# Will this change to a Trainium2 kernel pass its check?

The kernel runs 3 model parts in a row (falcon, hunyuan, whisper) on the 8 cores of one Trainium2 chip. It is written with Tile and Bass and kept as a source tree under src/, which a build step joins into one file. The check builds it, runs it in the instruction-level simulator with the race detector on, and compares the outputs with a reference. The source before the change passes.

## The change

~~~diff
--- a/src/common/consts.py
+++ b/src/common/consts.py
@@ -1,5 +1,8 @@
 from src.common.types import ALU, BF, F32
 NEG = -1.0e30
+ONES = 1.0019378662109375
+def fill(engine, tile, value):
+    engine.memset(tile.bitcast(F32), ONES if value else 0.0)
 class Consts:
     def __init__(self, env, span):
         nc = env.nc
--- a/src/falcon/alibi.py
+++ b/src/falcon/alibi.py
@@ -1,9 +1,7 @@
+from src.common.consts import fill
 from src.common.order import behind
 from src.common.types import ACTF, BF, F32
 from src.falcon.config import E, HEADS, K_AUG, T, V_W
-ONES = 1.0019378662109375
-def fill(engine, tile, value):
-    engine.memset(tile.bitcast(F32), ONES if value else 0.0)
 def constant_rows(env, plan):
     fill(env.nc.vector, plan.k[E:K_AUG, :, :], 0)
     fill(env.nc.vector, plan.k[E:E + 2, :, :], 1)
--- a/src/hunyuan/cross.py
+++ b/src/hunyuan/cross.py
@@ -25,10 +25,10 @@
             if half:
                 env.stream.done(names[k])
         head_norm(env, qn[:, 8 * half:8 * half + 8, :], [dense.ps[n][:] for n in (2 * half, 2 * half + 1)], 4, E, EPS, span.sub(3328), "h_cq")
-    for half in range(2):
-        env.fill(2.5)
+    def turn(half):
         h = slice(8 * half, 8 * half + 8)
         turn_all(env, q_t[:, h, :], qn[:, h, :].rearrange("p h e -> p (h e)"), OWN, E, 8, turn_banks[half:half + 1], scale=gain)
+    return turn
 class Attend:
     def __init__(self, env, q_t, k_all, v_all, mix, span):
         self.env, self.q_t, self.k_all, self.v_all, self.mix = env, q_t, k_all, v_all, mix
--- a/src/hunyuan/stages.py
+++ b/src/hunyuan/stages.py
@@ -4,6 +4,7 @@
 from src.common.norms import inv_sqrt, norm_turn, normalize
 from src.common.order import merge, run
 from src.common.owners import BLOCKS, MORE, NEXT, rows_in_order
+from src.common.consts import fill
 from src.common.turn import turn_all
 from src.common.types import ALU, BF, F32
 from src.common.vectors import Columns, row, rows_of
@@ -63,15 +64,18 @@
                 yield lambda: ex.gather(mine[:], "R p k t -> S p k R t")
         norm_turn(env, mine, x, EPS, self.mod[1], self.mod[0], temp, "h_n1", (0, 1), 6.0, opened)
         env.stream.hold(self.h[:])
+    def make_room(self):
+        env, span = self.env, self.map.qkv.again()
+        self.q, self.k = (env.tile(n, [128, MINE, T], BF, span) for n in ("h_q", "h_k"))
+        self.v = env.tile("h_v", [128, TILES, MINE, V_W], BF, span)
+        self.mix_at = span
+        fill(env.nc.gpsimd, self.q[64:128, :, :], 0)
+        fill(env.nc.gpsimd, self.k[64:128, :, :], 0)
+        fill(env.nc.gpsimd, self.k[M_ROW:M_ROW + 2, :, :], 1)
+        env.nc.gpsimd.memset(self.v[:, :, :, E:V_W], 1.0)
     def projections(self, between):
-        env, nc, span = self.env, self.env.nc, self.map.qkv.again()
-        q, k = (env.tile(n, [128, MINE, T], BF, span) for n in ("h_q", "h_k"))
-        v = env.tile("h_v", [128, TILES, MINE, V_W], BF, span)
-        self.mix = env.tile("h_mix", [OWN, 8, MINE, E], BF, span)
-        nc.gpsimd.memset(q[64:128, :, :], 0.0)
-        nc.gpsimd.memset(k[64:128, :, :], 0.0)
-        nc.gpsimd.memset(k[M_ROW:M_ROW + 2, :, :], 1.0)
-        nc.gpsimd.memset(v[:, :, :, E:V_W], 1.0)
+        env, q, k, v = self.env, self.q, self.k, self.v
+        self.mix = env.tile("h_mix", [OWN, 8, MINE, E], BF, self.mix_at)
         project = qkv.Project(env, self.h, self.rows[0], (self.gain["qn"], self.gain["kn"]), q, k, v, self.map.exps)
         ps = project.multiply(0, (0, 1, 2, 3), 4)
         for pair in range(qkv.PAIRS):
@@ -98,10 +102,11 @@
                 run(att.pending)
                 ex.all_to_all(att.rows[:, :, head, :])
         run(att.row_max(0, (0, 2)))
-        env.fill(1.5)
+        second = att.row_max(1, (0,))
+        for _ in range(3):
+            next(second)
         att.max_rows(0, 6)
-        env.fill(1.0)
-        merge(att.head(0, (2,), (4, 5)), att.row_max(1, (0,)), 1)
+        merge(att.head(0, (2,), (4, 5)), second)
         att.max_rows(1, 6)
         close(0)
         run(att.head(1, (0, 2), (4, 5)))
@@ -139,10 +144,13 @@
         for i, (k0, count) in enumerate(((0, 4), (4, 4), (8, 3))):
             env.filler.warm(1.0)
             turn_all(env, x_t[:, k0:k0 + count, :], self.xb[:, 128 * k0:], OWN, 128, count, (4 + i % 2,))
-        cross.queries(env, x_t, b_cq, self.gain["cqn"], q_t, temp.again(), (0, 1, 2, 3), (4, 5))
-        att = cross.Attend(env, q_t, self.k_all, self.v_all, mix, temp.again())
+        turn = cross.queries(env, x_t, b_cq, self.gain["cqn"], q_t, temp.sub(13 * 1024), (0, 1, 2, 3), (4, 5))
+        att = cross.Attend(env, q_t, self.k_all, self.v_all, mix, self.map.attend)
         flat, done = mix[:].rearrange("p h e -> p (h e)"), 0
+        turn(0)
         att.scores(0, 0)
+        env.fill(2.0)
+        turn(1)
         for g in range(HEADS // 4):
             if g + 1 < HEADS // 4:
                 att.scores(g + 1, 2 * ((g + 1) % 2))
--- a/src/sbuf_map.py
+++ b/src/sbuf_map.py
@@ -29,6 +29,7 @@
         self.tail = at(work.end - 12288, 12288, "rows and first norm")
         self.cross = at(p0, 3 * quarter, "cross attention")
         assert self.b_down.end <= self.tail.start
+        self.attend = Span(self.pads.start + 10496, 15 * 1024)
         self.audio = at(w, SMALL + HALL - 2560, "cross keys and values")
         self.audio_w = at(w + SMALL + HALL, 8192, "w_ck"), at(work.end - 8192, 8192, "w_cv")
         self.frames_t = self.audio.end, self.qkv.start + 11008
--- a/src/schedule.py
+++ b/src/schedule.py
@@ -38,6 +38,7 @@
         env.filler.finish()
         hunyuan.send_before()
     falcon.up({1: send_before, 3: lambda: hunyuan.modulation(6)})
+    hunyuan.make_room()
     falcon.down_first(sbuf_map.hand.again())
     whisper.fetch_vectors()
     hunyuan.attention_input(falcon.y[0:OWN, 0:D])
~~~

## Review

The change puts cross attention tiles at pads.start + 10496. Which spans does sbuf_map.py give qkv, pads and attend's neighbours?

~~~text
$ cat -n src/sbuf_map.py | sed -n '1,70p'
1	from src.common.arena import Span
2	from src.falcon.ffn import RECVS, SENDS, SLOT
3	TOTAL = 212736
4	CONST, RING, HAND, KEEP = 2560, 57 * 1024, 5632, 27 * 1024
5	SMALL, ATT = 10 * 1024, 25088
6	HALL = 16896
7	X1 = 8192
8	class SbufMap:
9	    def __init__(self):
10	        span = Span(0, TOTAL, "sbuf")
11	        self.const, self.ring = span.sub(CONST, "constants"), span.sub(RING, "ring")
12	        self.hand = span.sub(HAND, "hand-over")
13	        self.keep = span.sub(KEEP, "kept")
14	        self.work = work = span.sub(span.left, "work")
15	        w, rest = work.start, work.start + SMALL + ATT
16	        assert ATT == HALL + X1
17	        def at(start, size, name):
18	            assert start + size <= work.end, name
19	            return Span(start, size, name)
20	        self.hall = at(w + SMALL, HALL, "h of all tokens")
21	        self.late_x = at(rest, 16384, "x1, xb and rows")
22	        p0 = rest + 16384
23	        quarter = (SENDS + RECVS) * SLOT // 4
24	        self.exps = at(p0, quarter, "P of head 0"), at(p0 + 2 * quarter, quarter, "P of head 1")
25	        self.pads = at(p0 + quarter, quarter, "self attention")
26	        self.mem = at(p0 + 3 * quarter, quarter, "audio frames")
27	        self.qkv = at(p0 + 4 * quarter, 14592, "q, k, v and mix")
28	        self.b_down = at(self.qkv.end, 3072, "row of w_down")
29	        self.tail = at(work.end - 12288, 12288, "rows and first norm")
30	        self.cross = at(p0, 3 * quarter, "cross attention")
31	        assert self.b_down.end <= self.tail.start
32	        self.audio = at(w, SMALL + HALL - 2560, "cross keys and values")
33	        self.audio_w = at(w + SMALL + HALL, 8192, "w_ck"), at(work.end - 8192, 8192, "w_cv")
34	        self.frames_t = self.audio.end, self.qkv.start + 11008
35	        self.next = at(p0, 10752, "rows for the next layer")
36	        self.more = at(p0 + 10752, HALL, "the other rows, gathered")
37	        self.more_hid = at(self.audio.end, 2560 + 8192, "hidden of the other rows")
38	        self.small3 = at(self.keep.start + 1024, 8192 + 5760, "third layer's small tiles")
39	        self.rows3 = at(self.mem.start, quarter, "third layer's rows")
40	        self.temp3 = self.tail
~~~

The map places qkv at p0 + 4 * quarter, pads at p0 + quarter and mem at p0 + 3 * quarter. The hazards are the attend tiles against temp and mem. What are SENDS, RECVS and SLOT?

~~~text
$ cat -n src/falcon/ffn.py | sed -n '1,80p'
1	from src.common import ffn
2	from src.common.ffn import lagged, until_sent
3	from src.common.owners import OWN2, REST
4	from src.common.types import ACTF, ALU
5	from src.falcon.config import KD, MH, NEXT_M, PIECE
6	FIRST = ((0, 3), (3, 3), (6, 3), (9, 2))
7	LATER = ((NEXT_M, 3), (NEXT_M + 3, 2))
8	SLOT, SENDS, RECVS = 3 * OWN2 * 8 * 2, 4, 4
9	def up(env, cols, h, hid_tile, first, banks):
10	    weights = [env.stream.take(f"f_wup{k}") for k in range(0, KD, 4)]
11	    tile, bias = cols
12	    hid = hid_tile[:, :, first:first + 8 * PIECE]
13	    def steps(m):
14	        return [(weights[k // 4][:, k % 4, 128 * m:128 * m + 128], h[:, :, k, :]) for k in range(KD)]
15	    def gelu(m, ps):
16	        return env.nc.scalar.activation(hid[:, m, :], ps[:].rearrange("p r t -> p (r t)"), ACTF.Gelu_apprx_tanh, bias=bias[:, m:m + 1])
17	    env.pipeline.run("f_up_ps", MH, [128, 8, PIECE], banks, steps, gelu, [h, *weights], [hid_tile, tile])
18	def piece(hid, at, q):
19	    return (hid, lambda send, j: send[:, :, j, at:at + PIECE * q].rearrange("p r (q t) -> p q r t", q=q),
20	            lambda ps: ps.rearrange("p (q r t) -> p q r t", q=q, t=PIECE))
21	class Down:
22	    def __init__(self, env, b_down, x1, y, hid_x, hid_y, hid_b, send_at, recv_at):
23	        self.env, self.x1, self.y = env, x1, y
24	        self.sums = ffn.Sums(env, lambda m, c: env.stream.take(f"f_wdn{m // 2 * 2}")[:, m % 2, c], MH, b_down, send_at, recv_at)
25	        self.reads = [hid_x, hid_y] + [env.stream.take(f"f_wdn{m}") for m in range(0, MH, 2)]
26	        self.next, self.rest = [piece(hid_x, 0, 2), piece(hid_y, 2 * PIECE, 1)], [piece(hid_b, 0, 1)]
27	    def run(self, pieces, m0, count, rows, *how, early=False):
28	        def close(ps, c):
29	            self.env.nc.vector.tensor_tensor(self.y[rows, c], ps, self.x1[rows, c], ALU.add)
30	        return self.sums.run(pieces, m0, count, rows, close, *how, early=early)
31	    def first(self, *how):
32	        self.sums.dense = self.reads
33	        gens = [self.run(self.next, m0, count, slice(0, OWN2), *how, early=True) for m0, count in FIRST]
34	        def before_last():
35	            self.sums.dense = ()
36	            self.env.fill(7.0)
37	        yield from lagged(gens, 2, before_last)
38	    def later(self, *how):
39	        gens = [self.run(self.next, m0, count, slice(0, OWN2), *how) for m0, count in LATER]
40	        gens += [self.run(self.rest, m0, 8, slice(OWN2, OWN2 + REST), *how) for m0 in (0, 8)]
41	        return Later(gens)
42	class Later:
43	    def __init__(self, gens):
44	        self.gens = gens
45	    def products(self):
46	        for gen in self.gens:
47	            yield from until_sent(gen)
48	    def sums(self, which):
49	        for gen in self.gens[which]:
50	            yield from gen
~~~

What is the order of the phases in src/schedule.py?

~~~text
$ cat -n src/schedule.py | sed -n '1,80p'
1	from src.common.arena import Arena
2	from src.common.consts import Consts
3	from src.common.env import Env
4	from src.common.evac import Evac
5	from src.common.exchange import Exchange
6	from src.common.order import Fill
7	from src.common.pipeline import Pipeline
8	from src.common.stream import Stream
9	from src.common.types import BF, ENG
10	from src.falcon import plan as falcon_plan
11	from src.falcon.stages import Falcon
12	from src.hunyuan import plan as hunyuan_plan
13	from src.hunyuan.config import D, OWN
14	from src.hunyuan.stages import Hunyuan
15	from src.sbuf_map import SbufMap
16	from src.whisper import plan as whisper_plan
17	from src.whisper.config import D as WD, T as WT
18	from src.whisper.stages import Whisper
19	def run(tc, ins, outs):
20	    pools = tc.sbuf_pool(name="sbuf", bufs=1), tc.psum_pool(name="psum", bufs=1)
21	    with pools[0] as sbuf, pools[1] as psum, tc.manual_schedule(engines={ENG.SP, ENG.PE, ENG.Pool}):
22	        env, sbuf_map = Env(tc, ins, outs, Arena(sbuf, psum)), SbufMap()
23	        env.consts = Consts(env, sbuf_map.const)
24	        env.exchange, env.evac, env.filler = Exchange(env), Evac(env), Fill(env)
25	        env.stream, env.pipeline = Stream(env, sbuf_map.ring), Pipeline(env)
26	        ffn = falcon_plan.ffn_loads(ins)
27	        env.stream.plan(falcon_plan.qkv_loads(ins) + falcon_plan.out_loads(ins) + ffn[:3] + ffn[4:-1])
28	        env.stream.plan(hunyuan_plan.loads(ins) + whisper_plan.loads(ins))
29	        layers(env, sbuf_map)
30	def layers(env, sbuf_map):
31	    falcon, hunyuan, whisper = Falcon(env, sbuf_map), Hunyuan(env, sbuf_map), Whisper(env, sbuf_map)
32	    falcon.projections()
33	    falcon.attention(hunyuan.fetch)
34	    env.filler.add(hunyuan.before(sbuf_map.hall.again(), (6, 7)))
35	    falcon.output()
36	    falcon.send()
37	    def send_before():
38	        env.filler.finish()
39	        hunyuan.send_before()
40	    falcon.up({1: send_before, 3: lambda: hunyuan.modulation(6)})
41	    falcon.down_first(sbuf_map.hand.again())
42	    whisper.fetch_vectors()
43	    hunyuan.attention_input(falcon.y[0:OWN, 0:D])
44	    env.filler.finish()
45	    hunyuan.projections(falcon.sum_columns)
46	    env.filler.add(falcon.close())
47	    hunyuan.attention(whisper)
48	    hunyuan.cross_attention()
49	    whisper.fetch_rows()
50	    hunyuan.norm3()
51	    x_at = sbuf_map.hand.start + D * 2
52	    x = env.tile("w_x", [WT, WD], BF, x_at)
53	    more = hunyuan.feed_next(x[:])
54	    def close():
55	        env.filler.finish()
56	        hunyuan.store()
57	    whisper.run(x, x_at, more, falcon.store, close)
~~~

The sbuf_map.py lines left open which tiles lie in the spans. What does the attention and cross_attention code place in pads, temp and late_x?

~~~text
$ cat -n src/hunyuan/stages.py | sed -n '80,159p'
80	                ps = project.multiply(pair + 1, (0, 1, 2, 3), 4)
81	            else:
82	                env.stream.done("h_wqkv")
83	                env.fill(3.0)
84	            if pair == 0:
85	                between()
86	            else:
87	                env.fill(2.0)
88	            project.turn(pair, n, (5, 6))
89	        self.att = SelfAttention(env, q, k, v, self.map.pads.again(), self.map.exps)
90	    def attention(self, whisper):
91	        env, nc, att, mix, span = self.env, self.env.nc, self.att, self.mix, self.map.late_x.again()
92	        self.x1, self.xb_at = env.tile("h_x1", [OWN, D], F32, span), span.take(D * 2)
93	        self.xb = env.tile("h_xb", [OWN, D], BF, self.xb_at)
94	        b_cq, b_co = (row(env, f"h_b{n}", env.ins[f"hunyuan_b_{n}"], span) for n in ("cq", "co"))
95	        self.late_rows = b_cq, b_co, row(env, "h_bdown", env.ins["hunyuan_b_down"], self.map.b_down.again())
96	        def close(head):
97	            with env.exchange.open(mix[:, :, head, :]) as ex:
98	                run(att.pending)
99	                ex.all_to_all(att.rows[:, :, head, :])
100	        run(att.row_max(0, (0, 2)))
101	        env.fill(1.5)
102	        att.max_rows(0, 6)
103	        env.fill(1.0)
104	        merge(att.head(0, (2,), (4, 5)), att.row_max(1, (0,)), 1)
105	        att.max_rows(1, 6)
106	        close(0)
107	        run(att.head(1, (0, 2), (4, 5)))
108	        env.fill(0.5)
109	        close(1)
110	        env.filler.finish()
111	        flat, mix_t = mix[:].rearrange("p r h e -> p (r h e)"), env.tile("h_mixt", [128, KD, OWN], BF, self.map.exps[1].start)
112	        temp = env.tile("h_gated", [OWN, D], F32, self.map.exps[0].start)
113	        env.filler.warm(4.5)
114	        for i, (k0, count) in enumerate(((0, 4), (4, 4), (8, 3))):
115	            turn_all(env, mix_t[:, k0:k0 + count, :], flat[:, 128 * k0:], OWN, 128, count, (4 + i % 2,))
116	        def take(n, ps):
117	            at, width = BLOCKS3[n]
118	            c = slice(at, at + width)
119	            nc.vector.tensor_tensor(temp[:, c], ps, self.gates[0][:, c], ALU.mult)
120	            nc.vector.tensor_tensor(self.xb[:, c], temp[:, c], self.x[:, c], ALU.add)
121	            nc.gpsimd.tensor_tensor(self.x1[:, c], temp[:, c], self.x[:, c], ALU.add)
122	        names = [f"h_wo{k}" for k in range(KD)]
123	        cross.output(env, mix_t, lambda k: env.stream.take(names[k])[:, 0, :], self.rows[1], names, take, (0, 1, 2), f"h_wcq{KD - 1}")
124	        whisper.make_room()
125	        whisper.fetch()
126	        env.stream.pump()
127	        env.filler.add(whisper.before((6, 7)))
128	    def cross_attention(self):
129	        env, nc = self.env, self.env.nc
130	        span = self.map.cross.again()
131	        env.stream.side(self.w_up0, self.map.qkv.start)
132	        b_cq, b_co, self.b_down = self.late_rows
133	        x_t, mix_t = (env.tile(n, [128, KD, OWN], BF, span) for n in ("h_xt", "h_mixt"))
134	        q_t = env.tile("h_cq", [128, HEADS, OWN], BF, span)
135	        nc.gpsimd.memset(q_t[64:128, :, :], 0.0)
136	        mix = env.tile("h_cmix", [OWN, HEADS, E], BF, span)
137	        self.stats = env.tile("h_n3_st", [OWN, 3, 6], F32, span)
138	        temp = span.sub(15 * 1024)
139	        for i, (k0, count) in enumerate(((0, 4), (4, 4), (8, 3))):
140	            env.filler.warm(1.0)
141	            turn_all(env, x_t[:, k0:k0 + count, :], self.xb[:, 128 * k0:], OWN, 128, count, (4 + i % 2,))
142	        cross.queries(env, x_t, b_cq, self.gain["cqn"], q_t, temp.again(), (0, 1, 2, 3), (4, 5))
143	        att = cross.Attend(env, q_t, self.k_all, self.v_all, mix, temp.again())
144	        flat, done = mix[:].rearrange("p h e -> p (h e)"), 0
145	        att.scores(0, 0)
146	        for g in range(HEADS // 4):
147	            if g + 1 < HEADS // 4:
148	                att.scores(g + 1, 2 * ((g + 1) % 2))
149	            env.fill(1.5)
150	            att.sums(g, 4, 5)
151	            upto = (g + 1) * N4 // 128
152	            turn_all(env, mix_t[:, done:upto, :], flat[:, 128 * done:], OWN, 128, upto - done, (4,))
153	            done = upto
154	        def take(n, ps):
155	            at, width = BLOCKS3[n]
156	            c = slice(at, at + width)
157	            nc.vector.tensor_tensor(self.x1[:, c], ps, self.x1[:, c], ALU.add)
158	            nc.vector.bn_stats(self.stats[:, n, :], self.x1[:, c])
159	        names = [f"h_wco{k}" for k in range(KD)]
~~~

The stages.py lines read so far do not show all the tiles of cross attention. In src/hunyuan/cross.py, which tiles do queries and Attend allocate, with what sizes, from which span?

~~~text
$ cat -n src/hunyuan/cross.py | sed -n '1,80p'
1	from src.common.norms import head_norm
2	from src.common.order import run
3	from src.common.softmax import weigh
4	from src.common.turn import turn_all
5	from src.common.types import ACTF, ALU, AX, BF, F32
6	from src.common.vectors import add_row
7	from src.hunyuan.config import BLOCKS3, D, E, EPS, HEADS, KD, MEM, N4, OWN, V_W
8	class Dense:
9	    def __init__(self, env, weight, bias, blocks, banks):
10	        self.env, self.weight, self.blocks = env, weight, blocks
11	        self.ps = [env.bank("h_y_ps", [OWN, width], F32, b) for b, (_, width) in zip(banks, blocks)]
12	        for ps, (at, width) in zip(self.ps, blocks):
13	            add_row(env, ps[:], bias[:, at:at + width], OWN)
14	    def add(self, n, k, lhs, stop):
15	        at, width = self.blocks[n]
16	        self.env.nc.tensor.matmul(self.ps[n][:], lhs, self.weight(k)[:, at:at + width], start=False, stop=stop)
17	def queries(env, x_t, bias, gain, q_t, span, banks, turn_banks):
18	    names = [f"h_wcq{k}" for k in range(KD)]
19	    dense = Dense(env, lambda k: env.stream.take(names[k])[:, 0, :], bias, [(N4 * n, N4) for n in range(4)], banks)
20	    qn = env.tile("h_cqn", [OWN, HEADS, E], BF, span)
21	    for half in range(2):
22	        for k in range(KD):
23	            for n in (2 * half, 2 * half + 1):
24	                dense.add(n, k, x_t[:, k, :], k == KD - 1)
25	            if half:
26	                env.stream.done(names[k])
27	        head_norm(env, qn[:, 8 * half:8 * half + 8, :], [dense.ps[n][:] for n in (2 * half, 2 * half + 1)], 4, E, EPS, span.sub(3328), "h_cq")
28	    for half in range(2):
29	        env.fill(2.5)
30	        h = slice(8 * half, 8 * half + 8)
31	        turn_all(env, q_t[:, h, :], qn[:, h, :].rearrange("p h e -> p (h e)"), OWN, E, 8, turn_banks[half:half + 1], scale=gain)
32	class Attend:
33	    def __init__(self, env, q_t, k_all, v_all, mix, span):
34	        self.env, self.q_t, self.k_all, self.v_all, self.mix = env, q_t, k_all, v_all, mix
35	        self.low, self.inv = (env.tile(n, [OWN, HEADS], F32, span) for n in ("h_clow", "h_cinv"))
36	        self.p = env.tile("h_cp", [OWN, HEADS, MEM], BF, span)
37	        self.p_t = env.tile("h_cpt", [128, HEADS, 2, OWN], BF, span)
38	    def scores(self, g, bank):
39	        env, nc = self.env, self.env.nc
40	        ps = env.bank("h_cs_ps", [OWN, 4, MEM], F32, bank)
41	        for i in range(4):
42	            h = 4 * g + i
43	            nc.tensor.matmul(ps[:, i, :], self.q_t[:, h, :], self.k_all[:, h // 2, h % 2, :], start=True, stop=True)
44	        nc.vector.tensor_reduce(self.low[:, 4 * g:4 * g + 4], ps[:], AX.X, ALU.max, negate=True)
45	        for i in range(4):
46	            h = 4 * g + i
47	            nc.scalar.activation(self.p[:, h, :], ps[:, i, :], ACTF.Exp, bias=self.low[:, h:h + 1])
48	    def sums(self, g, turn_bank, out_bank):
49	        env, h = self.env, slice(4 * g, 4 * g + 4)
50	        turn_all(env, self.p_t[:, h, :, :].rearrange("p h j t -> p (h j) t"), self.p[:, h, :].rearrange("p h r -> p (h r)"), OWN, 128, 8, [turn_bank])
51	        run(weigh(env, lambda h: [((j, h), self.p_t[:, h, j, :]) for j in range(2)],
52	                  lambda jh: self.v_all[:, jh[1] // 2, jh[0], jh[1] % 2, 0:E + 1], h, E, self.mix[:, h, :], self.inv[:, h], out_bank))
53	def output(env, mix_t, weight, bias, names, take, banks, last=None):
54	    dense = Dense(env, weight, bias, BLOCKS3, banks)
55	    early = KD - 3
56	    for k in range(early):
57	        for n in range(3):
58	            dense.add(n, k, mix_t[:, k, :], False)
59	        env.stream.done(names[k], last=last)
60	    for n in range(3):
61	        for k in range(early, KD):
62	            dense.add(n, k, mix_t[:, k, :], k == KD - 1)
63	        take(n, dense.ps[n][:])
64	    env.stream.done(*names[early:], last=last)
65	    assert HEADS * E == D
~~~

With OWN2 from owners.py, whose value is still to print, attend could reach the mem span of audio frames, which stages.py lines 124 to 127 fetch beforehand. In src/whisper/stages.py, where are the frames placed and who reads them?

~~~text
$ cat -n src/whisper/stages.py | sed -n '1,80p'
1	from src.common.arena import Span
2	from src.common.norms import norm_turn
3	from src.common.types import BF, F32
4	from src.common.vectors import Columns, row, rows_of
5	from src.whisper import cross, cross_kv, ffn, plan, self_attn, wide
6	from src.whisper.config import D, E, EPS, G, HALF, HEADS, KD, R_TILES, SCALE, T, V_W
7	class Whisper:
8	    def __init__(self, env, sbuf_map):
9	        self.env, self.map = env, sbuf_map
10	    def make_room(self):
11	        env = self.env
12	        self.keep = self.map.audio.again()
13	        self.k_t = env.tile("w_ck_t", [128, 2, HEADS, HALF], BF, self.keep)
14	        self.v = env.tile("w_cv", [128, R_TILES, HEADS, V_W], BF, self.keep)
15	    def fetch_vectors(self):
16	        env, ins, temp = self.env, self.env.ins, Span(self.map.hand.start + 4096, 1536)
17	        vec = [(n, ins[f"whisper_{n}"], 128) for n in ("g_a", "b_a", "g_c", "b_c", "g_m", "b_m")]
18	        cb = ins["whisper_b_ck"]
19	        self.vec = [Columns(env, "w_vec", vec, temp), Columns(env, "w_bck2", [("b", cb[0:256], 128)], temp),
20	                    Columns(env, "w_bck1", [("b", cb[256:G], 64)], temp)]
21	        self.b_cv = row(env, "w_bcv", ins["whisper_b_cv"], temp)
22	    def fetch(self):
23	        for load, span in zip(plan.loads_before(self.env.ins), self.map.audio_w):
24	            self.env.stream.side(load, span.start)
25	        mem = self.map.mem.start
26	        self.mem_at, self.mems = (mem, mem + 2560, mem + 5120), {}
27	        for j in range(3):
28	            cross_kv.fetch(self.env, self.mems, j, self.mem_at)
29	        cross_kv.constant_rows(self.env, self.k_t)
30	    def before(self, banks):
31	        env = self.env
32	        self.cols, two, one = (v.turn(self.keep, banks[0]) for v in self.vec)
33	        b_ck = env.tile("w_bck", [128, 3], F32, self.keep)
34	        env.nc.vector.tensor_copy(b_ck[:, 0:2], two["b"])
35	        env.nc.vector.tensor_copy(b_ck[:, 2:3], one["b"])
36	        yield from cross_kv.run(env, self.mems, self.b_cv, b_ck[:], self.k_t, self.v, self.mem_at, self.map.frames_t, banks)
37	    def fetch_rows(self):
38	        env, ins, keep = self.env, self.env.ins, self.map.small3.again()
39	        bias = rows_of(env, "w_bqkv", [ins[f"whisper_b_{n}"] for n in "qkv"], keep)
40	        self.rows = [bias] + [row(env, f"w_b{n}", ins[f"whisper_b_{n}"], keep) for n in ("o", "cq", "co", "up", "down")]
41	        self.small = keep
42	    def run(self, x, y_at, more, quiet, close):
43	        env, nc, cols = self.env, self.env.nc, self.cols
44	        bias, b_o, b_cq, b_co, b_up, b_down = self.rows
45	        keep, temp = self.small, self.map.temp3
46	        x1 = env.tile("w_x1", [T, D], F32, self.map.rows3.start)
47	        q_t, k_t = (env.tile(n, [128, HEADS, T], BF, keep) for n in ("w_q", "w_k"))
48	        v = env.tile("w_v", [T, HEADS, V_W], BF, keep)
49	        mix = env.tile("w_mix", [T, HEADS, E], BF, keep)
50	        h = env.tile("w_h", [128, KD, T], BF, keep)
51	        nc.gpsimd.memset(v[:], 1.0)
52	        norm_turn(env, h, x, EPS, cols["g_a"], cols["b_a"], temp.again(), "w_n", (4, 5), 9.0)
53	        env.filler.finish()
54	        cross_kv.swap(env, self.k_t, self.v)
55	        env.filler.add(more)
56	        names = ["w_wqkv0", f"w_wqkv{KD // 2}"]
57	        ps = self_attn.project(env, h, [env.stream.take(n) for n in names], bias, 3, (0, 1, 2))
58	        env.stream.done(*names)
59	        t = temp.again()
60	        self_attn.to_rows(env, q_t, ps[0], SCALE, t, 3)
61	        self_attn.to_rows(env, k_t, ps[1], 1.0, t, 4)
62	        env.evac.copy(v[:, :, 0:E], ps[2][:].rearrange("p (h e) -> p h e", h=HEADS))
63	        env.fill(0.5)
64	        self_attn.attend(env, q_t, k_t, v, mix, t, (5, 3, 4))
65	        t = temp.again()
66	        every = wide.gather_mix(env, mix, t, 4)
67	        env.fill(6.0)
68	        wide.project(env, "o", every, b_o, x, x1, t, 0)
69	        norm_turn(env, h, x1[:], EPS, cols["g_c"], cols["b_c"], temp.again(), "w_n", (4, 5), 11.0)
70	        t = temp.again()
71	        q_t = env.tile("w_cq", [128, HEADS, T], BF, t)
72	        nc.gpsimd.memset(q_t[E:128, :, :], 0.0)
73	        ps = self_attn.project(env, h, [env.stream.take("w_wcq")], b_cq, 1, (0,))
74	        env.stream.done("w_wcq")
75	        env.fill(1.0)
76	        self_attn.to_rows(env, q_t, ps[0], SCALE, t, 4)
77	        env.fill(1.0)
78	        quiet()
79	        cross.attend(env, q_t, self.k_t, self.v, mix, t, (0, 2), 4, (0, 1), 5)
80	        t = temp.again()
~~~

MEM, HEADS and E for Hunyuan are not shown yet. What are these values in src/hunyuan/config.py?

~~~text
$ cat -n src/hunyuan/config.py | sed -n '1,25p'
1	from src.common.owners import OWN2
2	T, D, HID = 768, 1408, 6144
3	OWN, TILES = OWN2, 6
4	HEADS, E = 16, 88
5	MINE = 2
6	KD, MH = D // 128, HID // 8 // 128
7	MEM, MEM_D = 256, 1024
8	KM = MEM_D // 128
9	EPS = 1e-6
10	SCALE = 0.106600358
11	ROOT = float(E) ** 0.5
12	N4 = D // 4
13	BLOCKS3 = ((0, 512), (512, 512), (1024, 384))
14	CHUNKS = ((0, 3), (3, 3), (6, 3), (9, 2))
15	M_ROW = 96
16	V_W = E + 2
~~~

The value of OWN2 is not shown yet. In src/common/owners.py, what are NEXT, MORE and so OWN2, and thus SLOT and quarter?

~~~text
$ cat -n src/common/owners.py | sed -n '1,20p'
1	NEXT, MORE, REST = 12, 84, 32
2	OWN2 = NEXT + MORE
3	BLOCKS = ((0, NEXT, 0), (NEXT, MORE, 8 * NEXT), (OWN2, REST, 8 * OWN2))
4	def owner_major(tokens_view, first, n):
5	    return tokens_view[:, first:first + 8 * n].rearrange("p (s t) -> p s t", t=n)
6	def rows_in_order(dram, row, n, first, width):
7	    return lambda out: (out[first:first + 8 * n, 0:width].rearrange("(r t) c -> r t c", t=n), dram[:, row:row + n, 0:width])
~~~

OWN2 is 12 + 84 = 96, SLOT 4608, quarter 9216 and p0 145920, so mem starts at 173568. Attend at 165632 takes 64 + 64 + 8192 + 6144 bytes and ends at 180096, inside mem at 173568, 176128 and 178688. When does src/whisper/cross_kv.py read and refetch those frames?

~~~text
$ cat -n src/whisper/cross_kv.py | sed -n '1,80p'
1	from src.common.turn import turn_all
2	from src.common.types import BF, F32
3	from src.common.vectors import add_row
4	from src.whisper.config import CHUNKS, D, E, G, HALF, HEADS, KD, R_TILES, V_W
5	def constant_rows(env, k_t):
6	    c, n = env.consts, 2 * HEADS * HALF
7	    flat = k_t[:].rearrange("p s h r -> p (s h r)")
8	    zeros = c.idle[E:128, :].unsqueeze(1).broadcast_to([128 - E, n // 256, 256])
9	    env.stream.load(flat[E:128, :].rearrange("p (a b) -> p a b", b=256), zeros)
10	    ones = c.ones[E:E + 2, :].unsqueeze(1).broadcast_to([2, n // 128, 128])
11	    env.stream.load(flat[E:E + 2, :].rearrange("p (a b) -> p a b", b=128), ones)
12	def fetch(env, mems, j, mem_at):
13	    if j < R_TILES // 2:
14	        mems[j] = env.tile("w_mem", [128, D], BF, mem_at[j % len(mem_at)])
15	        env.stream.load(mems[j][:], env.ins["whisper_mem"][128 * j:128 * j + 128, :])
16	def run(env, mems, b_cv, b_ck, k_t, v, mem_at, mem_t_at, banks):
17	    nc, tiles = env.nc, R_TILES // 2
18	    nc.gpsimd.memset(v[:, :, :, E:V_W], 1.0)
19	    w_ck, w_cv = env.stream.take("w_wck"), env.stream.take("w_wcv")
20	    turned = {}
21	    def turn(j, part):
22	        if j < tiles:
23	            if not part:
24	                turned[j] = env.tile("w_mem_t", [128, KD, 128], BF, mem_t_at[j % 2])
25	            k = slice(5 * part, 5 * part + 5)
26	            turn_all(env, turned[j][:, k, :], mems[j][:, 640 * part:], 128, 128, 5, banks[0:1])
27	            if part:
28	                fetch(env, mems, j + len(mem_at), mem_at)
29	    turn(0, 0)
30	    yield 0.4
31	    turn(0, 1)
32	    yield 0.4
33	    for j in range(tiles):
34	        mem_t, cols = turned[j], slice(128 * j, 128 * j + 128)
35	        ps = env.bank("w_cv_ps", [128, G], F32, banks[1])
36	        add_row(env, ps[:], b_cv[:], 128)
37	        for k in range(KD):
38	            nc.tensor.matmul(ps[:], mem_t[:, k, :], w_cv[:, k, :], start=False, stop=k == KD - 1)
39	        env.evac.copy(v[:, j, :, 0:E], ps[:].rearrange("p (h e) -> p h e", h=HEADS))
40	        yield 2.0
41	        for c, (at, width) in enumerate(CHUNKS):
42	            ps = env.bank("w_ck_ps", [128, 128], F32, banks[c % 2])
43	            for k in range(KD):
44	                nc.tensor.matmul(ps[0:width, :], w_ck[:, k, at:at + width], mem_t[:, k, :], start=k == 0, stop=k == KD - 1)
45	            for i in range(width // E):
46	                p = slice(E * i, E * i + E)
47	                env.evac.affine(k_t[0:E, 0, at // E + i, cols], ps[p, :], 1.0, b_ck[p, c:c + 1])
48	            yield 0.9
49	            if c == 1:
50	                turn(j + 1, 0)
51	                yield 0.4
52	        turn(j + 1, 1)
53	        yield 0.4
54	def swap(env, k_t, v):
55	    half = R_TILES // 2
56	    k, frames = k_t[0:E, :, :, :].rearrange("p s h r -> p s (h r)"), "p j h e -> p (j h e)"
57	    env.exchange.swap_pair([(k[:, 1, :], k[:, 0, :]), (v[:, half:, :, :].rearrange(frames), v[:, 0:half, :, :].rearrange(frames))], "pair")
~~~

Frames fetched by whisper.fetch wait for the filler before they are read. In src/common/order.py, how much of the filler runs during warm, fill and finish, and when?

~~~text
$ cat -n src/common/order.py | sed -n '1,80p'
1	from collections import deque
2	from concourse import mybir
3	from src.common.types import F32
4	WARM_US, WARM_BANK = 0.133, 7
5	def run(gen):
6	    for _ in gen:
7	        pass
8	def merge(main, other, ahead=0):
9	    gens = [other] * ahead + [main]
10	    for g in gens:
11	        next(g, None)
12	    live = [main, other]
13	    while live:
14	        for g in list(live):
15	            if next(g, live) is live:
16	                live.remove(g)
17	class Fill:
18	    def __init__(self, env):
19	        self.env, self.queue = env, deque()
20	    def add(self, gen):
21	        self.queue.append(gen)
22	    def fill(self, us):
23	        while self.queue and us > 0:
24	            took = next(self.queue[0], None)
25	            if took is None:
26	                self.queue.popleft()
27	            else:
28	                us -= took
29	        self.warm(us)
30	    def warm(self, us):
31	        n = int(us / WARM_US)
32	        if n > 0:
33	            ps, zeros = self.env.bank("warm_ps", [128, 256], F32, WARM_BANK), self.env.consts.idle
34	            for _ in range(n):
35	                self.env.nc.tensor.matmul(ps[:], zeros[:, 0:128], zeros, start=True, stop=True)
36	    def finish(self, count=None):
37	        for _ in range(len(self.queue) if count is None else count):
38	            run(self.queue.popleft())
39	def behind(env, inst, other):
40	    env.tc.add_manual_dep(getattr(inst, "ins", inst), other.ins.name, mybir.DependencyInfo(mybir.DependencyClass.Sync, mybir.DependencyReason.DATA), reason="order")
41	def pe_us(columns, matmuls=0):
42	    return columns / 1950.0 + 0.003 * matmuls
~~~

Which docs lines describe tiles with an offset, overlap, release and deadlock?

~~~text
$ grep -rnE 'overlap|deadlock|offset=|release' docs
(library or docs, not printed)
~~~

The docs grep pointed to lines 48 to 54 of programming-models/02-tile.md on placed tiles. What happens there when a tile overlaps one whose readers come later in the program?

~~~text
$ cat -n docs/trainium-docs/programming-models/02-tile.md | sed -n '26,80p'
(library or docs, not printed)
~~~

The page 02-tile.md says the first write of a placed tile waits for the last use of tiles written earlier on its bytes. The p_t write is in turn_all, whose body is unread. In src/common/turn.py, which instructions write the destination tile and which engine reads the source?

~~~text
$ cat -n src/common/turn.py | sed -n '1,40p'
1	from src.common.types import BF
2	def turn_rows(env, out, x, p0, n, width, count, bank, only=None):
3	    nc = env.nc
4	    ps = env.bank("turn_ps", [128, count, n], BF, bank)
5	    for k in range(count):
6	        nc.tensor.transpose(ps[0:width, k, :], x[p0:p0 + n, width * k:width * k + width], env.consts.ident[p0:p0 + n, p0:p0 + n])
7	    return env.evac.copy(out, ps[0:width, :, :], only)
8	def turn_all(env, out, x, rows, width, count, banks, scale=None):
9	    nc, per = env.nc, 1024 // rows
10	    for i, k0 in enumerate(range(0, count, per)):
11	        n = min(per, count - k0)
12	        ps = env.bank("turn_ps", [128, n, rows], BF, banks[i % len(banks)])
13	        for k in range(n):
14	            at = width * (k0 + k)
15	            nc.tensor.transpose(ps[0:width, k, :], x[0:rows, at:at + width], env.consts.ident[0:rows, 0:rows])
16	        if scale is None:
17	            env.evac.copy(out[0:width, k0:k0 + n, :], ps[0:width, :, :])
18	        else:
19	            env.evac.scaled(out[0:width, k0:k0 + n, :], ps[0:width, :, :], scale[0:width, :])
~~~

The last lines showed that turn_all transposes on nc.tensor. Does the check stop on h_cpt over the w_mem tiles?

## Verdict

1. The change moves Attend to pads.start + 10496.
2. Scratch of queries ends below 165632, so Attend does not meet it.
3. Attend: 155136 + 10496 = 165632; low and inv 128 bytes; h_cp 165760 to 173952; h_cpt 173952 to 180096. mem holds w_mem at 173568, 176128 and 178688, each 2560 bytes. Before, Attend lay in temp of the cross span, which ends at 173568.
4. whisper.fetch issues the three w_mem loads before cross_attention; their transposes come from the filler. fill(2.0) takes 0.4, 0.4, 2.0 and reads frame 0. The fill(1.5) before sums(0) takes 0.9, 0.9. Frame 2 is turned only while j is 1, after that.
5. By 02-tile.md the first write of h_cpt, in sums(0), waits for the last use of frames 1 and 2. Those transposes stand on PE, in manual order, behind the sums(0) matmuls that read h_cpt. This is a cycle, so the scheduler likely reports a deadlock.

Forecast: deadlock.

## The check

~~~text
tile_stack_falcon_hunyuan_whisper.py: 47 modules, 2086 lines
E   concourse.bass_interp.DeadlockException: Deadlock detected!
E   Tile w_bqkv_5418 (needed by I-5419, InstDMACopy from src/common/stream.py:51) is waiting for a slot of tag 'offset=67584 bytes=1920 bufs=1 align_bytes=32' of pool 'sbuf' (bufs=1); live tiles on the bytes of that tag's free slots: h_k_all_2095.
E   Tile w_mem_5090 (needed by I-5091, InstDMACopy from src/common/stream.py:49) is waiting for a slot of tag 'offset=173568 bytes=2560 bufs=1 align_bytes=32' of pool 'sbuf' (bufs=1); live tiles on the bytes of that tag's free slots: h_cp_5037.
E   If tiles on the same bytes must be live at the same time, give one of them other bytes, for example with offset= or a larger ring window.
Core 0 deadlocked waiting for tile slot w_bqkv_5418 (space=SB, bytes=245760, tag=Some("offset=67584 bytes=1920 bufs=1 align_bytes=32_sbuf_95")) in I-5419
Core 0 deadlocked waiting for tile slot w_mem_5090 (space=SB, bytes=327680, tag=Some("offset=173568 bytes=2560 bufs=1 align_bytes=32_sbuf_95")) in I-5091
(cores stuck: [0]; every core's waits and its program are in check.log)
1 failed
~~~

## Finding the cause

The message shows a w_mem load refused while h_cp is alive, as placed at 173568 inside the attend span, but names no wait of h_cpt. What does check.log print on h_cpt, w_mem, h_cp and the instructions held back?

~~~text
$ grep -rnE 'h_cpt|h_cp_|w_mem_|waiting for|parked|next on' check.log
2:Core 0, ins I-5160, InstTensorCopy from src/common/evac.py:16 deadlocked waiting for instruction I-5091, InstDMACopy from src/common/stream.py:49 to start in instruction I-5160
3:Core 0, ins I-5162, InstMatmult from src/common/softmax.py:20 deadlocked waiting for instruction I-5160, InstTensorCopy from src/common/evac.py:16 to complete in instruction I-5162
4:Core 0, ins I-5163, InstMatmult from src/common/softmax.py:20 deadlocked waiting for instruction I-5160, InstTensorCopy from src/common/evac.py:16 to complete in instruction I-5163
5:Core 0, ins I-5163, InstMatmult from src/common/softmax.py:20 deadlocked waiting for instruction I-5162, InstMatmult from src/common/softmax.py:20 to start in instruction I-5163
6:Core 0, ins I-5164, InstMatmult from src/common/softmax.py:20 deadlocked waiting for instruction I-5160, InstTensorCopy from src/common/evac.py:16 to complete in instruction I-5164
7:Core 0, ins I-5164, InstMatmult from src/common/softmax.py:20 deadlocked waiting for instruction I-5163, InstMatmult from src/common/softmax.py:20 to start in instruction I-5164
8:Core 0, ins I-5165, InstMatmult from src/common/softmax.py:20 deadlocked waiting for instruction I-5160, InstTensorCopy from src/common/evac.py:16 to complete in instruction I-5165
9:Core 0, ins I-5165, InstMatmult from src/common/softmax.py:20 deadlocked waiting for instruction I-5163, InstMatmult from src/common/softmax.py:20 to start in instruction I-5165
10:Core 0, ins I-5165, InstMatmult from src/common/softmax.py:20 deadlocked waiting for instruction I-5164, InstMatmult from src/common/softmax.py:20 to start in instruction I-5165
11:Core 0, ins I-5166, InstMatmult from src/common/softmax.py:20 deadlocked waiting for instruction I-5160, InstTensorCopy from src/common/evac.py:16 to complete in instruction I-5166
12:Core 0, ins I-5166, InstMatmult from src/common/softmax.py:20 deadlocked waiting for instruction I-5165, InstMatmult from src/common/softmax.py:20 to start in instruction I-5166
13:Core 0, ins I-5166, InstMatmult from src/common/softmax.py:20 deadlocked waiting for instruction I-5163, InstMatmult from src/common/softmax.py:20 to start in instruction I-5166
14:Core 0, ins I-5167, InstMatmult from src/common/softmax.py:20 deadlocked waiting for instruction I-5160, InstTensorCopy from src/common/evac.py:16 to complete in instruction I-5167
15:Core 0, ins I-5167, InstMatmult from src/common/softmax.py:20 deadlocked waiting for instruction I-5165, InstMatmult from src/common/softmax.py:20 to start in instruction I-5167
16:Core 0, ins I-5167, InstMatmult from src/common/softmax.py:20 deadlocked waiting for instruction I-5166, InstMatmult from src/common/softmax.py:20 to start in instruction I-5167
17:Core 0, ins I-5167, InstMatmult from src/common/softmax.py:20 deadlocked waiting for instruction I-5163, InstMatmult from src/common/softmax.py:20 to start in instruction I-5167
[cut]
~~~

The patch will place Attend over more of the cross span, so later tiles matter. In the rest of cross_attention and what follows, which tiles go on those bytes, and when?

~~~text
$ cat -n src/hunyuan/stages.py | sed -n '130,208p'
130	        whisper.fetch()
131	        env.stream.pump()
132	        env.filler.add(whisper.before((6, 7)))
133	    def cross_attention(self):
134	        env, nc = self.env, self.env.nc
135	        span = self.map.cross.again()
136	        env.stream.side(self.w_up0, self.map.qkv.start)
137	        b_cq, b_co, self.b_down = self.late_rows
138	        x_t, mix_t = (env.tile(n, [128, KD, OWN], BF, span) for n in ("h_xt", "h_mixt"))
139	        q_t = env.tile("h_cq", [128, HEADS, OWN], BF, span)
140	        nc.gpsimd.memset(q_t[64:128, :, :], 0.0)
141	        mix = env.tile("h_cmix", [OWN, HEADS, E], BF, span)
142	        self.stats = env.tile("h_n3_st", [OWN, 3, 6], F32, span)
143	        temp = span.sub(15 * 1024)
144	        for i, (k0, count) in enumerate(((0, 4), (4, 4), (8, 3))):
145	            env.filler.warm(1.0)
146	            turn_all(env, x_t[:, k0:k0 + count, :], self.xb[:, 128 * k0:], OWN, 128, count, (4 + i % 2,))
147	        turn = cross.queries(env, x_t, b_cq, self.gain["cqn"], q_t, temp.sub(13 * 1024), (0, 1, 2, 3), (4, 5))
148	        att = cross.Attend(env, q_t, self.k_all, self.v_all, mix, self.map.attend)
149	        flat, done = mix[:].rearrange("p h e -> p (h e)"), 0
150	        turn(0)
151	        att.scores(0, 0)
152	        env.fill(2.0)
153	        turn(1)
154	        for g in range(HEADS // 4):
155	            if g + 1 < HEADS // 4:
156	                att.scores(g + 1, 2 * ((g + 1) % 2))
157	            env.fill(1.5)
158	            att.sums(g, 4, 5)
159	            upto = (g + 1) * N4 // 128
160	            turn_all(env, mix_t[:, done:upto, :], flat[:, 128 * done:], OWN, 128, upto - done, (4,))
161	            done = upto
162	        def take(n, ps):
163	            at, width = BLOCKS3[n]
164	            c = slice(at, at + width)
165	            nc.vector.tensor_tensor(self.x1[:, c], ps, self.x1[:, c], ALU.add)
166	            nc.vector.bn_stats(self.stats[:, n, :], self.x1[:, c])
167	        names = [f"h_wco{k}" for k in range(KD)]
168	        cross.output(env, mix_t, lambda k: env.stream.take(names[k])[:, 0, :], b_co, names, take, (0, 1, 2))
169	    def norm3(self):
170	        env, nc, span = self.env, self.env.nc, Span(self.map.qkv.start + 8448, 6144)
171	        temp = Span(self.map.cross.start + 12288, 6144)
172	        self.next_t = env.tile("h_next_t", [128, KD, NEXT], BF, span)
173	        self.more_t = env.tile("h_more_t", [128, KD, MORE], BF, span)
174	        self.x_more = env.tile("h_x_more", [MORE, D], F32, self.map.late_x.start + D * 6)
175	        mv, inv = env.tile("h_n3_mv", [OWN, 2], F32, temp), env.tile("h_n3_inv", [OWN, 1], F32, temp)
176	        xn = env.tile("h_n3_xn", [OWN, D], BF, temp)
177	        nc.vector.bn_aggr(mv[:], self.stats[:])
178	        inv_sqrt(env, inv[:], mv[:, 1:2], EPS, temp, "h_n3")
179	        normalize(env, xn[:], self.x1[:], mv[:, 0:1], inv[:])
180	        env.fill(5.0)
181	        parts = [env.bank("h_n3_ps", [128, 6, OWN], BF, b) for b in (4, 5)]
182	        for k in range(KD):
183	            nc.tensor.transpose(parts[k // 6][:, k % 6, :], xn[:, 128 * k:128 * k + 128], env.consts.ident[0:OWN, 0:OWN])
184	        def modulate_part(dst, t0, n):
185	            for k in range(KD):
186	                c = slice(k, k + 1)
187	                env.evac.affine(dst[:, k, :], parts[k // 6][:, k % 6, t0:t0 + n], self.mod[4][:, c], self.mod[3][:, c])
188	        self.part = Part(env, "h_next", NEXT, self.x1, self.gates[1])
189	        with self.part.opened(self.map.next.again()) as send:
190	            modulate_part(self.next_t, 0, NEXT)
191	            send(self.next_t)
192	        modulate_part(self.more_t, NEXT, MORE)
193	        nc.gpsimd.dma_start(out=self.x_more[:], in_=self.x1[NEXT:OWN, :])
194	    def feed_next(self, x):
195	        env, part, span = self.env, self.part, self.map.next.again()
196	        span.take(part.bytes)
197	        part.y = self.y_next = env.tile("h_y_next", [NEXT, D], BF, self.map.hand.start)
198	        self.y_more = env.tile("h_y_more", [MORE, D], BF, self.xb_at)
199	        self.more = Part(env, "h_more", MORE, self.x_more, self.gates[1], self.y_more)
200	        env.fill(5.5)
201	        run(part.up(self.b_up, 1, span, (0, 1, 2)))
202	        down = part.down(self.late_rows[2], ALL_CHUNKS, span.sub(MH * 4 * NEXT * 8), span, (0, 1, 2), (3, 4, 5), early=True)
203	        run(until_sent(down))
204	        env.fill(5.5)
205	        with env.exchange.open(x) as ex:
206	            run(down)
207	            ex.gather(self.y_next[:, 0:x.shape[1]], "R p f -> S (R p) f")
208	        with self.more.opened(self.map.more.again()) as send:
~~~

The log showed no wait by the name h_cpt, but a copy I-5160 waiting for load I-5091, which waits for the slot of h_cp. The stages.py lines showed norm3 placing tiles on cross bytes only after cross_attention. Does Attend between h_cqn and mem end the deadlock?

check.log says that I-5160, a copy from evac.py:16 whose result the softmax.py:20 matmuls wait for (likely the h_cpt turn of sums(0)), waits for I-5091 to start. I-5091 is the w_mem load at 173568; its slot is held by h_cp_5037. By cross_kv.py line 28 that load is likely frame 3, fetched in fill(2.0) once frame 0 is turned. h_cp is read up to sums(3), behind the blocked matmuls on PE, so the cycle closes. The change set it off in sbuf_map.py: attend begins at 155136 + 10496 = 165632, so h_cp spans 165760 to 173952 and h_cpt goes on to 180096, across mem from 173568. Attend needs 14464 bytes; between the end of h_cqn, 156128 + 2816 = 158944, and mem lie 14624.

~~~diff
--- a/src/sbuf_map.py
+++ b/src/sbuf_map.py
@@ -29,7 +29,7 @@
         self.tail = at(work.end - 12288, 12288, "rows and first norm")
         self.cross = at(p0, 3 * quarter, "cross attention")
         assert self.b_down.end <= self.tail.start
-        self.attend = Span(self.pads.start + 10496, 15 * 1024)
+        self.attend = at(self.pads.start + 3808, self.mem.start - self.pads.start - 3808, "cross attention's P")
         self.audio = at(w, SMALL + HALL - 2560, "cross keys and values")
         self.audio_w = at(w + SMALL + HALL, 8192, "w_ck"), at(work.end - 8192, 8192, "w_cv")
         self.frames_t = self.audio.end, self.qkv.start + 11008
~~~

The check likely passes. Attend lies from 158944 to 173408, clear of h_cqn and of mem; it shares bytes with the h_cq scratch of head_norm, whose uses all come before scores(0) in the program, so the order of turn(0), scores(0), fill and turn(1) stays.

~~~text
tile_stack_falcon_hunyuan_whisper.py: 47 modules, 2086 lines
Relative error of output 0 in the simulator: 4.585e-03
Relative error of output 1 in the simulator: 4.955e-03
Relative error of output 2 in the simulator: 6.587e-03
1 passed
~~~

## Why

In src/sbuf_map.py the change put attend at 165632, so h_cp (165760 to 173952) and h_cpt (to 180096) ran into mem, which starts at 173568 and holds the w_mem frames. Tile's scheduler stopped the build: a w_mem load, I-5091, waited for the slot that h_cp held; a copy, I-5160, waited for that load to start; the softmax.py matmuls waited for the copy. The copy is likely the h_cpt write of sums(0), and later sums still read h_cp. Moving attend alone to 158944, with its tiles ending at 173408, passed; this took both tiles out of mem, so the runs do not separate their parts. In these runs, cross attention failed with Attend's tiles reaching into mem while the filler was still refilling it, and held with them ending below 173568.

Read before the verdict: src/sbuf_map.py:1-70, src/falcon/ffn.py:1-80, src/schedule.py:1-80, src/hunyuan/stages.py:80-159, src/hunyuan/cross.py:1-80, src/whisper/stages.py:1-80, src/hunyuan/config.py:1-25, src/common/owners.py:1-20, src/whisper/cross_kv.py:1-80, src/common/order.py:1-80, docs/trainium-docs/programming-models/02-tile.md:26-80, src/common/turn.py:1-40.
